# Will this change to a Trainium2 kernel pass its check?

The kernel runs 3 model parts in a row (vitl, musicgen, llama1b) on the 8 cores of one Trainium2 chip. It is written with Tile and Bass and kept as a source tree under src/, which a build step joins into one file. The check builds it, runs it in the instruction-level simulator with the race detector on, and compares the outputs with a reference. The source before the change passes.

## The change

~~~diff
--- a/src/schedule.py
+++ b/src/schedule.py
@@ -89,10 +89,9 @@
     fold.products(k, "vitl_fold", [vitl_mlp.products(v)], 3)
     consts.fill(k, 4, 2, v.wo[:, 0:512])
     vitl_attn.divide(k, v, 1)
-    vitl_attn.turn(k, v, 1, (0,))
     own[0].sums()
     k.stream.some(3, "load_w1", behind=[first.recv[1]], depth=3)
-    vitl_attn.turn(k, v, 1, (1,))
+    vitl_attn.turn(k, v, 1)
     own[0].scales()
     fold.biases(k, "vitl_fold_out", [vitl_mlp.products(v)], 3)
     vitl_mlp.prepare(k, v)
@@ -103,10 +102,12 @@
     vitl_attn.project(k, v, 1)
     x.scatter_half(second)
     own[0].low()
+    mg_prepare.source_flip(k, m)
     vitl_mlp.scale(k, v)
     consts.preload(k, F.Sigmoid)
     fold.products(k, "mg_fold", mg_prepare.products(m, "attn"), 3)
     fold.biases(k, "mg_fold_out", mg_prepare.products(m, "attn"), 3)
+    mg_prepare.source(k, m)
     own[1].open()
     consts.fill(k, 8, 2, v.wo[:, 0:512])
     vitl_mlp.up(k, v, 0)
@@ -123,9 +124,7 @@
     mg_prepare.scale(k, m, "wq", "g_a", range(4, 8))
     own[1].low()
     out[0].open()
-    mg_prepare.source_flip(k, m)
     mg_prepare.scale(k, m, "wk", "g_a", range(4))
-    mg_prepare.source(k, m)
     consts.fill(k, 3, 3, v.wo[:, 0:512])
     out[0].sums()
     k.stream.some(4, "load_w2", behind=[first.recv[1]], depth=3)
@@ -195,8 +194,8 @@
     x.scatter_half(first)
     mg_attn.peaks(k, m, 1)
     cross[0].open()
+    cross[0].sums()
     fold.products(k, "mg_fold_m", mg_prepare.products(m, "mlp"), 3)
-    cross[0].sums()
     k.stream.some(4, "load_w4", behind=[first.recv[1]], depth=3)
     cross[0].scales()
     fold.biases(k, "mg_fold_m_out", mg_prepare.products(m, "mlp"), 3)
~~~

## Review

The change moves vitl_attn.turn, mg_prepare.source_flip, mg_prepare.source and cross[0].sums within src/schedule.py. What is the order of calls in lines 1 to 80 of src/schedule.py before the change?

~~~text
$ cat -n src/schedule.py | sed -n '1,80p'
1	from concourse import mybir
2	from src.common import consts, fold
3	from src.common.core import Core
4	from src.common.exchange import Exchange
5	from src.common.ops import F
6	from src.common.stream import LARGE, Stream
7	from src.common.vectors import Gains
8	from src.common.work import Half
9	from src.llama1b import down as llama_down
10	from src.llama1b import gate as llama_gate
11	from src.llama1b import merge as llama_merge
12	from src.llama1b import rows as llama_rows
13	from src.llama1b.plan import Plan as LlamaPlan
14	from src.musicgen import attn as mg_attn
15	from src.musicgen import cross as mg_cross
16	from src.musicgen import mlp as mg_mlp
17	from src.musicgen import own as mg_own
18	from src.musicgen import prepare as mg_prepare
19	from src.musicgen.plan import Plan as MgPlan
20	from src.vitl import attn as vitl_attn
21	from src.vitl import enter as vitl_enter
22	from src.vitl import mlp as vitl_mlp
23	from src.vitl import own as vitl_own
24	from src.vitl.plan import Plan as VitlPlan
25	E = mybir.EngineType
26	def store_half(k, out, h, rows, engines=()):
27	    engines = engines or [k.nc.sync]
28	    for q in range(4):
29	        at = out[192 * h : 192 * h + 192, 256 * q : 256 * q + 256]
30	        engines[q % len(engines)].dma_start(out=at.rearrange("(r i) f -> i r f", i=24), in_=rows[32 * q : 32 * q + 24])
31	def run(tc, ins, outs):
32	    k = Core(tc, ins, outs)
33	    k.stream = Stream(k)
34	    k.half = [Half(k, h) for h in (0, 1)]
35	    v, m, l = VitlPlan(k), MgPlan(k), LlamaPlan(k)
36	    k.first, k.gains = Gains(k, "first", [*v.first, *l.gains]), Gains(k, "gains", [*v.gains, *m.gains])
37	    k.filler = m.wo[:, 0:512]
38	    k.x = Exchange(k, [l.xT, l.all, *(t for w in k.half for t in (*w.recv, w.hT, w.rows, w.rows1))])
39	    with tc.manual_schedule(engines={E.Activation, E.DVE, E.Pool, E.SP}):
40	        stages(k, v, m, l, outs)
41	    k.x.close()
42	def stages(k, v, m, l, outs):
43	    merging = llama_merge.Merging(k, l)
44	    enter(k, v, m, l)
45	    out = vitl(k, v, m, l, merging)
46	    musicgen(k, v, m, l, merging, out)
47	    llama1b(k, v, m, l, merging, outs)
48	def enter(k, v, m, l):
49	    x, (first, second) = k.x, k.half
50	    vitl_enter.load(k, v)
51	    k.first.load(k.nc.scalar)
52	    v.cols.load(k.nc.scalar)
53	    vitl_enter.load_biases(k, v)
54	    consts.build(k)
55	    mine, theirs, last = v.loads(), m.loads(), l.loads()
56	    k.stream.plan([*mine, *theirs[:9]])
57	    for both in (last[0:2], last[2:4]):
58	        k.stream.by_turns(both)
59	    k.stream.plan([*theirs[9:], *last[4:]])
60	    k.stream.some(3, "load_first")
61	    k.gains.load(k.nc.sync)
62	    consts.preload(k, F.Exp)
63	    vitl_enter.scales(k, v)
64	    k.first.spread(7)
65	    for w in k.half:
66	        vitl_enter.leave(k, v, w.h)
67	        x.normed(w)
68	    llama_merge.diagonals(k, l)
69	    consts.rest(k)
70	    v.cols.spread(6)
71	    consts.fill(k, 7, 1, v.wk[:, 0:4, :])
72	    vitl_enter.heads(k, v, 0)
73	    k.stream.some(12, "load_entry", behind=[second.hT])
74	    vitl_enter.heads(k, v, 1)
75	def vitl(k, v, m, l, merging):
76	    x, (first, second) = k.x, k.half
77	    own = [vitl_own.attention(k, v, h) for h in (0, 1)]
78	    out = [vitl_own.result(k, v, h) for h in (0, 1)]
79	    vitl_attn.peaks(k, v, 0)
80	    consts.fill(k, 8, 4, v.wk[:, 0:4, :])
~~~

Lines 1 to 80 showed the enter stage and the manual schedule over Activation, DVE, Pool and SP at line 39; the moved calls lie further on. In which order do lines 75 to 155 call turn, source_flip, source and the steps between?

~~~text
$ cat -n src/schedule.py | sed -n '80,159p'
80	    consts.fill(k, 8, 4, v.wk[:, 0:4, :])
81	    vitl_attn.divide(k, v, 0)
82	    vitl_attn.turn(k, v, 0)
83	    vitl_attn.weigh(k, v, 0)
84	    vitl_attn.project(k, v, 0)
85	    x.scatter_half(first)
86	    vitl_attn.peaks(k, v, 1)
87	    own[0].open()
88	    k.gains.spread(3)
89	    fold.products(k, "vitl_fold", [vitl_mlp.products(v)], 3)
90	    consts.fill(k, 4, 2, v.wo[:, 0:512])
91	    vitl_attn.divide(k, v, 1)
92	    vitl_attn.turn(k, v, 1, (0,))
93	    own[0].sums()
94	    k.stream.some(3, "load_w1", behind=[first.recv[1]], depth=3)
95	    vitl_attn.turn(k, v, 1, (1,))
96	    own[0].scales()
97	    fold.biases(k, "vitl_fold_out", [vitl_mlp.products(v)], 3)
98	    vitl_mlp.prepare(k, v)
99	    vitl_attn.weigh(k, v, 1)
100	    own[0].normalize()
101	    own[0].leave()
102	    x.normed(first)
103	    vitl_attn.project(k, v, 1)
104	    x.scatter_half(second)
105	    own[0].low()
106	    vitl_mlp.scale(k, v)
107	    consts.preload(k, F.Sigmoid)
108	    fold.products(k, "mg_fold", mg_prepare.products(m, "attn"), 3)
109	    fold.biases(k, "mg_fold_out", mg_prepare.products(m, "attn"), 3)
110	    own[1].open()
111	    consts.fill(k, 8, 2, v.wo[:, 0:512])
112	    vitl_mlp.up(k, v, 0)
113	    k.stream.some(7, "load_c2", behind=[first.hT])
114	    own[1].sums()
115	    vitl_mlp.down(k, v, 0, (0,))
116	    mg_prepare.scale(k, m, "wq", "g_a", range(4))
117	    vitl_mlp.down(k, v, 0, (1,))
118	    x.scatter_half(first)
119	    own[1].scales()
120	    own[1].normalize()
121	    own[1].leave()
122	    x.normed(second)
123	    mg_prepare.scale(k, m, "wq", "g_a", range(4, 8))
124	    own[1].low()
125	    out[0].open()
126	    mg_prepare.source_flip(k, m)
127	    mg_prepare.scale(k, m, "wk", "g_a", range(4))
128	    mg_prepare.source(k, m)
129	    consts.fill(k, 3, 3, v.wo[:, 0:512])
130	    out[0].sums()
131	    k.stream.some(4, "load_w2", behind=[first.recv[1]], depth=3)
132	    consts.fill(k, 2, 3, v.wo[:, 0:512])
133	    out[0].scales()
134	    consts.fill(k, 2, 3, v.wo[:, 0:512])
135	    out[0].normalize()
136	    out[0].leave()
137	    x.normed(first)
138	    mg_prepare.scale(k, m, "wk", "g_a", range(4, 8))
139	    vitl_mlp.up(k, v, 1)
140	    fold.products(k, "mg_fold_c", mg_prepare.products(m, "cross"), 3)
141	    mg_prepare.scale(k, m, "wv", "g_a")
142	    fold.biases(k, "mg_fold_c_out", mg_prepare.products(m, "cross"), 3)
143	    consts.preload(k, F.Exp)
144	    consts.fill(k, 3, 3, v.wo[:, 0:512])
145	    return out[1]
146	def musicgen(k, v, m, l, merging, out):
147	    x, (first, second) = k.x, k.half
148	    own = [mg_own.attention(k, h, v.y[h]) for h in (0, 1)]
149	    cross = [mg_own.cross(k, h) for h in (0, 1)]
150	    result = mg_own.result(k, 0)
151	    mg_attn.heads(k, m, 0)
152	    k.stream.some(7, "load_c3", behind=[first.hT])
153	    k.pool_after(first.hT)
154	    seen = x.gather_rows(6, v.y[0], first.rows, 24, hold=True)
155	    mg_attn.peaks(k, m, 0)
156	    vitl_mlp.down_pe(k, v, 1, (0,))
157	    mg_attn.divide(k, m, 0)
158	    mg_attn.turn(k, m, 0)
159	    vitl_mlp.down_out(k, v, 1, (0,))
~~~

Lines 80 to 159 showed source_flip at 126 and source at 128, which the change moves ahead of mg_prepare.scale for wq and wk, own[1] and vitl_mlp.up. Which instructions, engines, queues and tiles do mg_prepare.source_flip and source use?

~~~text
$ cat -n src/musicgen/prepare.py | sed -n '1,80p'
1	from src.common.banks import b16
2	from src.common import fold
3	from src.common.ops import F, group
4	def source_flip(k, p):
5	    nc, bank = k.nc, k.banks[2]
6	    with k.section("mg_source_flip") as s:
7	        b = b16(bank)
8	        for j in range(6):
9	            ins = nc.tensor.transpose(b[:, 128 * j : 128 * j + 128], p.mem[:, j::6], k.consts.ident[:])
10	        nc.scalar.wait_ge(s.pe.sem, s.pe(ins))
11	        s.act(nc.scalar.activation(out=p.memT[:].rearrange("p j t -> p (j t)"), in_=b[:, 0:768], func=F.Copy))
12	        s.until(s.pe, p.mem, k.consts.ident)
13	        s.until(s.act, p.memT, bank)
14	def source(k, p):
15	    nc, bank = k.nc, k.banks[2]
16	    with k.section("mg_source") as s:
17	        group(k, s, bank[:, 0:128], [(p.ck[:, j, :], p.memT[:, j, :]) for j in range(6)])
18	        n = group(k, s, bank[:, 128:256], [(p.memT[:, j, :], p.cv[:, j, :]) for j in range(6)])
19	        nc.vector.wait_ge(s.pe.sem, n)
20	        s.dve(nc.vector.tensor_copy(out=p.kT[:], in_=bank[:, 0:128]))
21	        s.dve(nc.vector.tensor_copy(out=p.v[:], in_=bank[:, 128:256]))
22	        s.dve(nc.vector.memset(p.zero[:], 0.0))
23	        s.until(s.pe, p.memT, p.ck, p.cv)
24	        s.until(s.dve, p.kT, p.v, p.zero, bank)
25	def products(p, name):
26	    return {"attn": [([p.wq, p.wk, p.wv], "b_a", p.bias, None)], "cross": [([p.cq], "b_c", p.cbias, None)], "mlp": [([p.up], "b_m", p.ubias, None)]}[name]
27	def scale(k, p, name, gain, tiles=range(8)):
28	    fold.scale(k, f"mg_scale_{name}", [getattr(p, name)], gain, tiles)
~~~

Lines 4 to 24 showed source_flip reading p.mem, writing p.memT through banks[2] on Activation, and source reading p.ck and p.cv and writing p.kT, p.v and p.zero on DVE. Where does the plan of musicgen place these tiles?

~~~text
$ cat -n src/musicgen/plan.py | sed -n '1,80p'
1	from src.common.ops import BF16, F32
2	from src.common.stream import behind_own
3	class Plan:
4	    def __init__(self, k):
5	        a, ins = k.arena, k.ins
6	        self.ins = {n.removeprefix("musicgen_"): ins[n] for n in ins if n.startswith("musicgen_")}
7	        self.wq, self.wk, self.wv, self.cq = (a.place(f"mg_{n}", f"mg_{n}", [128, 8, 128], BF16) for n in ("wq", "wk", "wv", "cq"))
8	        self.ck, self.cv = (a.place(f"mg_{n}", f"mg_{n}", [128, 6, 128], BF16) for n in ("ck", "cv"))
9	        self.wo, self.co = (a.place(f"mg_{n}", f"mg_{n}", [128, 1024], BF16) for n in ("wo", "co"))
10	        self.up = a.place("mg_up", "mg_up", [128, 8, 512], BF16)
11	        self.down = a.place("mg_down", "mg_down", [128, 4, 1024], BF16)
12	        self.mem = a.place("vitl_entry", "mem", [128, 768], BF16)
13	        self.memT = a.place("vitl_entry", "memT", [128, 6, 128], BF16)
14	        self.kT = a.place("heads", "mem_kT", [128, 128], BF16)
15	        self.v = a.place("heads", "mem_v", [128, 128], BF16)
16	        self.bias = a.place("const", "mg_bias", [128, 3], F32)
17	        self.cbias = a.place("const", "mg_cbias", [128, 1], F32)
18	        self.ubias = a.place("const", "mg_ubias", [128, 4], F32)
19	        self.zero = a.place("const", "mg_zero", [128, 1], F32)
20	        self.gains = [(n, self.ins[n][:]) for n in ("g_a", "b_a", "g_c", "b_c", "g_m", "b_m")]
21	    def loads(self):
22	        i = self.ins
23	        t = lambda n: behind_own(i[n][:, :])
24	        source = lambda n: i[n][:, :].rearrange("(p j) e -> p j e", j=6)
25	        return [(self.mem, i["mem"][:, :]), (self.ck, source("w_ck")), (self.cv, source("w_cv")),
26	                (self.wq, t("w_q")), (self.wk, t("w_k")), (self.wv, t("w_v")), (self.wo, i["w_o"][:, :]), (self.cq, t("w_cq")), (self.co, i["w_co"][:, :]),
27	                (self.up, t("w_up")), (self.down, i["w_down"][:, :].rearrange("(m p) e -> p m e", p=128))]
~~~

Lines 12 to 15 and 19 placed memT in the region vitl_entry, kT and v in the region heads and zero in const. What does the plan of vitl place in vitl_entry?

~~~text
$ cat -n src/vitl/plan.py | sed -n '1,29p'
1	from src.common.norm import Moments
2	from src.common.ops import BF16, F32
3	from src.common.stream import behind_own
4	from src.common.vectors import Columns
5	class Plan:
6	    def __init__(self, k):
7	        a, ins = k.arena, k.ins
8	        i = self.ins = {n.removeprefix("vitl_"): ins[n] for n in ins if n.startswith("vitl_")}
9	        self.wq, self.wk, self.wv = (a.place(f"vitl_{n}", f"vitl_{n}", [128, 8, 128], BF16) for n in ("wq", "wk", "wv"))
10	        self.wo = a.place("vitl_wo", "vitl_wo", [128, 1024], BF16)
11	        self.up = a.place("vitl_up", "vitl_up", [128, 8, 512], BF16)
12	        self.down = a.place("vitl_down", "vitl_down", [128, 4, 1024], BF16)
13	        entry = lambda name, shape, dtype=BF16: a.place("vitl_entry", name, shape, dtype)
14	        self.y = [a.place("vitl_y", f"vitl_y{h}", [128, 256], BF16) for h in (0, 1)]
15	        self.xown = [entry(f"xown{h}", [96, 256]) for h in (0, 1)]
16	        self.scaled = [entry(f"xscaled{h}", [128, 192], F32) for h in (0, 1)]
17	        self.b_o, self.b_down = (a.place("const", f"vitl_{n}", [4, 256], BF16) for n in ("b_o", "b_down"))
18	        self.gate = [a.place("flipT", f"vitl_gate{m}", [128, 192], F32, at=768 * m) for m in range(4)]
19	        self.moments = Moments(k, "const", "mx", 2)
20	        self.first = [("g_a", i["g_a"][:]), ("b_a", i["b_a"][:])]
21	        self.gains = [("vitl_g_m", i["g_m"][:]), ("vitl_b_m", i["b_m"][:])]
22	        self.cols = Columns(k, "vitl", [(n, i[b][:].unsqueeze(0)) for n, b in (("bq", "b_q"), ("bk", "b_k"), ("bv", "b_v"), ("bup", "b_up"))])
23	        self.bup = a.place("const", "vitl_up_bias", [128, 4], F32)
24	        self.bgate = a.place("const", "vitl_gate_bias", [128, 4], F32)
25	    def loads(self):
26	        i = self.ins
27	        t = lambda n: behind_own(i[n][:, :])
28	        return [(self.wk, t("w_k")), (self.wq, t("w_q")), (self.wv, t("w_v")), (self.wo, i["w_o"][:, :]), (self.up, t("w_up")),
29	                (self.down, i["w_down"][:, :].rearrange("(m p) e -> p m e", p=128))]
~~~

Plan lines 12 to 13 of musicgen place mem and memT after xown and xscaled. How does a section order accesses and free tiles?

~~~text
$ cat -n src/common/core.py | sed -n '1,54p'
1	from concourse import mybir
2	from src.common.arena import Arena
3	from src.common.banks import Banks
4	ENGINES = ("pe", "act", "dve", "pool", "sp")
5	SETS = 4
6	class Count:
7	    def __init__(self, sem):
8	        self.sem, self.n = sem, 0
9	    def __call__(self, ins, by=1):
10	        ins.then_inc(self.sem, by)
11	        self.n += by
12	        return self.n
13	class Section:
14	    def __init__(self, core, name):
15	        self.core, self.name, self.done, self.last = core, name, {}, []
16	        turn = core.turn % SETS
17	        core.turn += 1
18	        self.counts = self.pe, self.act, self.dve, self.pool, self.sp = [Count(s) for s in core.sets[turn]]
19	    def __enter__(self):
20	        self.guard = self.core.tc.tile_critical(name=self.name, done=self.done)
21	        self.guard.__enter__()
22	        return self
23	    def ends(self, count, *tensors):
24	        self.done.setdefault((count.sem, count.n), []).extend(t[:] for t in tensors)
25	    def until(self, count, *tensors):
26	        self.last.append((count, tensors))
27	    def rest(self, *tensors):
28	        self.last += [(count, tensors) for count in self.counts]
29	    def __exit__(self, *exc):
30	        for count, tensors in [*self.last, *((count, ()) for count in self.counts)]:
31	            if count.n:
32	                self.done.setdefault((count.sem, count.n), []).extend(t[:] for t in tensors)
33	        return self.guard.__exit__(*exc)
34	class Core:
35	    def __init__(self, tc, ins, outs):
36	        self.tc, self.nc, self.ins, self.outs = tc, tc.nc, ins, outs
37	        self.arena, self.banks = Arena(tc.nc), Banks(tc.nc)
38	        self.sets = [[tc.alloc_semaphore(f"s{i}_{e}") for e in ENGINES] for i in range(SETS)]
39	        self.turn = 0
40	    def section(self, name):
41	        return Section(self, name)
42	    def half_banks(self, h):
43	        return [self.banks.of(h, 1, i) for i in (0, 1)]
44	    def pool_after(self, tensor):
45	        g = self.nc.gpsimd
46	        with self.section("pool_after") as s:
47	            g.keepalive_nop([g.lower_ap(tensor[:])])
48	            s.pool(g.nop())
49	            s.until(s.pool, tensor)
50	    def tensors_of(self, *views, but=()):
51	        found = {v.tensor.name: v.tensor for v in (x[:] for x in views)}
52	        for t in but:
53	            found.pop(t[:].tensor.name, None)
54	        return list(found.values())
~~~

Core lines 13 to 33 showed that each section takes one of four semaphore sets by turn and hands Tile a done map of counts to tensors, so moving a section changes which sections share a set. Which pages of docs state the rules for done and the reuse of a semaphore by a later section?

~~~text
$ grep -rnE done= docs
(library or docs, not printed)
~~~

The grep pointed to docs/trainium-docs/programming-models/02-tile.md lines 118 to 160, whose line 147 says that values count from the entry so that sections may share a semaphore. What does Tile order between sections, and what does the kernel have to order itself?

~~~text
$ cat -n docs/trainium-docs/programming-models/02-tile.md | sed -n '132,172p'
(library or docs, not printed)
~~~

The page says that for a section with done= Tile puts a body instruction behind earlier work on the tensors that it accesses, raises the body's own waits on a listed semaphore by its count at entry, and holds the body's increments back until the count of the section before is complete; ordering the body's instructions against each other and listing true values are left to the kernel. source_flip and source use banks[2]. Which bank does of(h, t, head) give, and is banks[2] one of them?

~~~text
$ cat -n src/common/banks.py | sed -n '1,12p'
1	from src.common.ops import BF16, F32
2	class Banks:
3	    def __init__(self, nc):
4	        self.t = [nc.alloc_psum_tensor(f"bank{i}", [128, 512], F32) for i in range(8)]
5	    def of(self, half, tile, i):
6	        return self.t[4 * half + 2 * tile + i]
7	    def half(self, half):
8	        return self.t[4 * half : 4 * half + 4]
9	    def __getitem__(self, i):
10	        return self.t[i]
11	def b16(bank):
12	    return bank[:].bitcast(BF16)
~~~

Banks lines 4 to 10 put half 0 in t[0] to t[3], so banks[2] is of(0, 1, 0). Which lines of src/ name a bank, so that tenants between the old and the new places are known?

~~~text
$ grep -rnE banks src
src/vitl/mlp.py:27:        s.until(s.dve, p.bup, *(p.gate[m] for m in tiles), *(k.banks.half(h)[m] for m in tiles))
src/vitl/enter.py:15:    nc, m, c, bank, dve = k.nc, p.moments, k.consts, k.banks[0], k.nc.vector
src/vitl/enter.py:40:    nc, w, m, c, bank, dve = k.nc, k.half[h], p.moments, k.consts, k.banks[2 + h], k.nc.vector
src/musicgen/cross.py:11:        s.until(s.dve, w.qT, p.cbias, k.banks.of(h, 0, 1))
src/musicgen/mlp.py:12:        s.until(s.act, p.ubias, *(k.banks.half(h)[m] for m in tiles))
src/musicgen/prepare.py:1:from src.common.banks import b16
src/musicgen/prepare.py:5:    nc, bank = k.nc, k.banks[2]
src/musicgen/prepare.py:15:    nc, bank = k.nc, k.banks[2]
src/common/mix.py:1:from src.common.banks import b16
src/common/mix.py:8:            bank, n = b16(k.banks.of(w.h, t, 0)), vs[0][1]
src/common/mix.py:24:    return k.banks.of(w.h, t, 0)
src/common/mix.py:29:            bank, vs = k.banks.of(w.h, t, 1), values(t)
src/common/mix.py:58:    s.act(nc.scalar.activation(out=w.send[t][:, LEFT], in_=k.banks.of(w.h, t, 0)[0:TILE, :], func=F.Copy))
src/common/mix.py:60:    s.dve(nc.vector.tensor_copy(out=w.send[t][:, RIGHT], in_=k.banks.of(w.h, t, 1)[0:TILE, :]))
src/common/mix.py:61:    s.ends(s.act, w.send[t], k.banks.of(w.h, t, 0))
src/common/mix.py:62:    s.ends(s.dve, w.send[t], k.banks.of(w.h, t, 1))
src/common/mix.py:65:        n = group(k, s, k.banks.of(w.h, t, i)[0:TILE, :], [(lhsT, rhs[:, cols]) for lhsT, rhs in pairs])
src/common/mix.py:71:                s.act(k.nc.scalar.activation(out=w.send[t][:, cols], in_=k.banks.of(w.h, t, i)[0:TILE, :], func=F.Copy))
src/common/mix.py:72:                s.ends(s.act, k.banks.of(w.h, t, i))
src/common/owner.py:8:        self.bank, self.side = (k.banks.of(w.h, 0, i) for i in (0, 1))
src/common/owner.py:73:    nc, side = k.nc, k.banks.of(w.h, 0, 1)
src/common/core.py:3:from src.common.banks import Banks
src/common/core.py:37:        self.arena, self.banks = Arena(tc.nc), Banks(tc.nc)
src/common/core.py:42:    def half_banks(self, h):
src/common/core.py:43:        return [self.banks.of(h, 1, i) for i in (0, 1)]
src/common/mlp.py:5:        bank = k.banks.of(w.h, m // 2, m % 2)[:, 0:192]
src/common/mlp.py:15:        s.ends(s.pe, k.banks.of(w.h, t, 0), k.banks.of(w.h, t, 1))
src/common/project.py:3:    nc, bank = k.nc, k.banks.of(w.h, 0, 1)
src/common/project.py:19:            s.until(s.dve, w.hT, w.qT, w.kT, biases, k.banks.of(w.h, 0, 1))
src/common/project.py:24:            s.until(s.act, w.v, k.banks.of(w.h, 1, 1))
src/common/project.py:28:    nc, bank = k.nc, k.banks.of(w.h, 1, 1)
src/common/consts.py:91:            ins = k.nc.tensor.matmul(k.banks[bank][:], lhsT=k.consts.ident[:], rhs=rows, start=True, stop=True)
src/common/consts.py:93:        s.until(s.pe, k.consts.ident, k.banks[bank], *k.tensors_of(rows))
src/common/vectors.py:1:from src.common.banks import b16
src/common/vectors.py:19:        b = b16(k.banks[bank])
src/common/vectors.py:27:            s.until(s.dve, self.raw, self.wide, k.banks[bank])
src/common/vectors.py:50:                ins = nc.tensor.matmul(k.banks[bank][:, i : i + 1], lhsT=self.row[:, 128 * i : 128 * i + 128], rhs=k.consts.ones[:, 0:1], start=True, stop=True)
src/common/vectors.py:53:            s.dve(nc.vector.tensor_copy(out=self.wide[:], in_=k.banks[bank][:, 0:n]))
src/common/vectors.py:55:            s.until(s.dve, self.wide, k.banks[bank])
src/common/fold.py:3:    bank = k.banks[bank]
(61 lines in all)
~~~

Owner line 8 takes banks.of(h, 0, 0) and banks.of(h, 0, 1), so own[0] holds t[0] and t[1]; no owner of half 0 or 1 holds t[2]. What does turn in src/common/mix.py require of counts, tiles and the list of tiles passed to it?

~~~text
$ cat -n src/common/mix.py | sed -n '1,60p'
1	from src.common.banks import b16
2	from src.common.ops import A, F, LEFT, RIGHT, TILE, flat_tiles, group, tile
3	def turn(k, name, w, values, tiles=(0, 1)):
4	    nc = k.nc
5	    with k.section(f"{name}_turn{w.h}") as s:
6	        for t in tiles:
7	            vs = values(t)
8	            bank, n = b16(k.banks.of(w.h, t, 0)), vs[0][1]
9	            for head in (0, 1):
10	                for i in range(len(vs)):
11	                    col = (head * len(vs) + i) * TILE
12	                    ins = nc.tensor.transpose(bank[0:n, col : col + TILE], w.probs[t][:, head, n * i : n * i + n], k.consts.ident[0:TILE, 0:TILE])
13	            p, cols = s.pe(ins), 2 * len(vs) * TILE
14	            dst, src = w.flipT[t][0:n, 0:cols], bank[0:n, 0:cols]
15	            if t == 0 or w.h:
16	                nc.scalar.wait_ge(s.pe.sem, p)
17	                s.act(nc.scalar.activation(out=dst, in_=src, func=F.Copy))
18	            else:
19	                nc.vector.wait_ge(s.pe.sem, p)
20	                s.dve(nc.vector.tensor_copy(out=dst, in_=src))
21	            s.ends(s.act if t == 0 or w.h else s.dve, w.flipT[t], bank_of(k, w, t))
22	        s.until(s.pe, *(w.probs[t] for t in tiles), k.consts.ident)
23	def bank_of(k, w, t):
24	    return k.banks.of(w.h, t, 0)
25	def mix(k, name, w, values, bias, in_a_row=False, tiles=(0, 1)):
26	    nc = k.nc
27	    with k.section(f"{name}_mix{w.h}") as s:
28	        for t in tiles:
29	            bank, vs = k.banks.of(w.h, t, 1), values(t)
30	            for head in (0, 1):
31	                r = slice(64 * head, 64 * head + 64)
32	                for i, (v, n) in enumerate(vs):
33	                    col = (head * len(vs) + i) * TILE
34	                    ins = nc.tensor.matmul(bank[r, 0:TILE], lhsT=v[0:n, r], rhs=w.flipT[t][0:n, col : col + TILE], start=i == 0, stop=i == len(vs) - 1)
35	            n = s.pe(ins)
36	            src, dst = bank[:, 0:TILE], w.mixT[:, tile(t)]
37	            if in_a_row:
38	                src = src.rearrange("p (r t i) -> p r t i", r=4, t=2)
39	                dst = flat_tiles(w.mixT[:])[:, :, 4 * t : 4 * t + 4, :].rearrange("p t r i -> p r t i")
40	            if w.h:
41	                nc.scalar.wait_ge(s.pe.sem, n)
42	                s.act(nc.scalar.activation(out=dst, in_=src, func=F.Identity, bias=bias, scale=1.0))
43	            else:
44	                nc.vector.wait_ge(s.pe.sem, n)
45	                s.dve(nc.vector.tensor_scalar(out=dst, in0=src, scalar1=bias, scalar2=None, op0=A.add))
46	            s.until(s.act if w.h else s.dve, bank)
47	        s.until(s.pe, *(w.flipT[t] for t in tiles), *k.tensors_of(*(v for t in tiles for v, _ in values(t))))
48	        s.until(s.act if w.h else s.dve, w.mixT, *k.tensors_of(bias))
49	def project(k, name, w, wo, tiles=(0, 1)):
50	    with k.section(f"{name}_project{w.h}") as s:
51	        for t in tiles:
52	            send_tile(k, s, w, t, [(w.mixT[:, tile(t)], wo[:])])
53	        s.until(s.pe, w.mixT, wo)
54	def send_tile(k, s, w, t, pairs):
55	    nc = k.nc
56	    n = products(k, s, w, t, pairs)
57	    nc.scalar.wait_ge(s.pe.sem, n - 1)
58	    s.act(nc.scalar.activation(out=w.send[t][:, LEFT], in_=k.banks.of(w.h, t, 0)[0:TILE, :], func=F.Copy))
59	    nc.vector.wait_ge(s.pe.sem, n)
60	    s.dve(nc.vector.tensor_copy(out=w.send[t][:, RIGHT], in_=k.banks.of(w.h, t, 1)[0:TILE, :]))
~~~

Turn lines 6 to 22 list flipT and the bank of each tile on Activation at its own count for half 1, so one section with both tiles lists the same tensors. What does a stream load issue, on which queue, in which order, and what do behind and depth make it wait for?

~~~text
$ cat -n src/common/stream.py | sed -n '1,43p'
1	RING = 12
2	RUN = 1024
3	DEPTH = 8
4	class Stream:
5	    def __init__(self, core):
6	        self.core, self.next, self.parts = core, 0, []
7	        self.ring = [core.tc.alloc_semaphore(f"load{i}") for i in range(RING)]
8	    def plan(self, loads):
9	        self.parts += [(tensor, *part) for tensor, source in loads for part in in_runs(tensor, source)]
10	    def by_turns(self, loads):
11	        parts = [[(tensor, *part) for part in in_runs(tensor, source)] for tensor, source in loads]
12	        self.parts += [part for turn in zip(*parts) for part in turn]
13	    def some(self, n, name, behind=(), depth=DEPTH):
14	        nc, core = self.core.nc, self.core
15	        if behind:
16	            with core.section(f"{name}_behind") as s:
17	                nc.sync.keepalive_nop([nc.sync.lower_ap(t[:]) for t in behind])
18	                s.sp(nc.sync.nop())
19	                s.until(s.sp, *behind)
20	        now, self.parts = self.parts[:n], self.parts[n:]
21	        done, under_way, raised = {}, [], {}
22	        with core.tc.tile_critical(name=name, done=done):
23	            for tensor, dst, src in now:
24	                sem = self.ring[self.next % RING]
25	                self.next += 1
26	                if len(under_way) == depth:
27	                    nc.sync.wait_ge(*under_way.pop(0))
28	                nc.sync.dma_start(out=dst, in_=src).then_inc(sem, 16)
29	                raised[sem] = raised.get(sem, 0) + 16
30	                under_way.append((sem, raised[sem]))
31	                done[(sem, raised[sem])] = [t[:] for t in core.tensors_of(tensor)]
32	def behind_own(w):
33	    return w.rearrange("(q p e) c -> p q (e c)", q=4, e=2)
34	def in_runs(tensor, src):
35	    dst = tensor[:]
36	    if len(dst.shape) == 3 and dst.shape[1] == 2 * src.shape[1]:
37	        dst = dst.rearrange("p (q e) c -> p q (e c)", e=2)
38	    if len(dst.shape) == 2:
39	        return [(dst, src)]
40	    rows, cols = dst.shape[1:]
41	    step = max(1, 1024 // cols)
42	    part = lambda x, j, at: x[:, j : min(j + step, rows), at : min(at + RUN, cols)]
43	    return [(part(dst, j, at), part(src, j, at)) for j in range(0, rows, step) for at in range(0, cols, RUN)]
~~~

Stream lines 13 to 43 put loads on nc.sync by runs: 3 for load_first, then 12 for load_entry, which are wo, four of up, four of down, mem, ck and cv, ahead of both moves. The hazards weighed are bank sharing, loads and set rotation. Does the changed kernel pass the check?

## Verdict

1. The change joins two turns of half 1 behind own[0].sums, moves source_flip and source ahead of own[1].open, and puts cross[0].sums before the mg_fold_m products.
2. Banks: source_flip and source use banks[2] (prepare.py 5, 15). Owners hold only of(h,0,0) and of(h,0,1) (owner.py 8), here banks 0, 1, 4 and 5. Turn of half 1 uses 4 and 6. The fold keeps bank 3; cross[0] uses 0 and 1. The fill (consts.py 91-93) and vitl_mlp.up list their banks.
3. Loads: runs 3 + 12 (wo 1, up 4, down 4, mem, ck, cv) end with load_entry at schedule.py 73, before both places.
4. Counts: the order of sections rotates the four sets differently. For a semaphore listed in done=, Tile raises the body's own waits by the count at entry and holds the body's increments back until the count of the section before is complete (02-tile.md 157). Merged turn lists each flipT and bank at its own Activation count (mix.py 21).
5. Cross-core reuse of recv was not opened in Tile's collective code; it stays open. Set rotation weighs most and comes out ordered.

Forecast: passes.

## The check

~~~text
tile_stack_vitl_musicgen_llama1b.py: 37 modules, 1473 lines
Relative error of output 0 in the simulator: 3.860e-03
Relative error of output 1 in the simulator: 5.911e-03
Relative error of output 2 in the simulator: 6.882e-03
1 passed
~~~

## What the pass rests on

The run printed 1 passed with three relative errors below 7e-03, which matches the answer given. The order of memT between source_flip and source rests on prepare.py line 13, which lists memT and bank at the Activation count. Do preload and fill in src/common/consts.py give PE another wait on Activation between the two?

~~~text
$ cat -n src/common/consts.py | sed -n '62,93p'
62	        v.wait_ge(s.dve.sem, z)
63	        by_row = c.ident[0:TILE, 0:TILE].rearrange("p (q i) -> p i q", i=12)
64	        quads = c.ident[:].rearrange("p (q i) -> p q i", i=QUAD)
65	        own, odd = quads[:, :, 0:OWN], quads[:, :, 1:OWN:2]
66	        with nc.allow_low_precision("sums of one 1 and zeros"):
67	            s.dve(v.tensor_reduce(out=c.sel12[:, 0:12], in_=by_row, axis=X, op=A.add))
68	            for t in (0, 1):
69	                s.dve(v.tensor_reduce(out=c.sel[:, t, 12 * t : 12 * t + 12], in_=by_row, axis=X, op=A.add))
70	        n = s.dve(v.tensor_reduce(out=c.avg[:, 0:QUAD], in_=quads.rearrange("p q i -> p i q"), axis=X, op=A.add))
71	        s.dve(v.tensor_copy(out=c.comp[:].rearrange("p (q i) -> p q i", q=4), in_=own))
72	        s.dve(v.tensor_copy(out=c.odd[:].rearrange("p (q i) -> p q i", q=4), in_=odd))
73	        for e in (0, 1):
74	            rows = odd.rearrange("p (b e) i -> p e b i", e=2)[:, e].unsqueeze(1).broadcast_to([128, 2, 2, OWN // 2])
75	            s.dve(v.tensor_copy(out=c.pick[:, e, :].rearrange("p (a b i) -> p a b i", a=2, b=2)[:, :, :, 0 : OWN // 2], in_=rows))
76	        s.dve(v.tensor_copy(out=c.bias[:].rearrange("p (q i) -> p q i", q=4)[:, :, 0:OWN], in_=c.ident[0:4, 0:4].unsqueeze(2).broadcast_to([4, 4, OWN])))
77	        v.wait_ge(s.dve.sem, n)
78	        n = s.dve(v.tensor_scalar(out=c.avg[:, 0:QUAD], in0=c.avg[:, 0:QUAD], scalar1=0.25, scalar2=None, op0=A.mult))
79	        v.wait_ge(s.dve.sem, n)
80	        s.dve(v.tensor_copy(out=c.avg[:, QUAD:128].rearrange("p (q i) -> p q i", q=3), in_=c.avg[:, 0:QUAD].unsqueeze(1).broadcast_to([128, 3, QUAD])))
81	        s.until(s.pool, c.mask, c.ones, c.full)
82	        s.until(s.dve, c.ident, c.sel, c.sel12, c.pick, c.bias, c.avg, c.comp, c.odd)
83	def preload(k, func):
84	    with k.section("table") as s:
85	        s.act(k.nc.scalar.activation(out=k.consts.dummy[:, 1:2], in_=k.consts.dummy[:, 0:1], func=func))
86	        s.rest(k.consts.dummy)
87	def fill(k, n, bank, rows=None):
88	    rows = k.filler if rows is None else rows
89	    with k.section("fill") as s:
90	        for _ in range(n):
91	            ins = k.nc.tensor.matmul(k.banks[bank][:], lhsT=k.consts.ident[:], rhs=rows, start=True, stop=True)
92	        s.pe(ins)
93	        s.until(s.pe, k.consts.ident, k.banks[bank], *k.tensors_of(rows))
~~~

Lines 83 to 93 show that preload touches dummy on Activation and issues nothing on PE, and no fill stands between source_flip and source, so these lines give PE no wait on Activation between the two. Does the kernel still pass when prepare.py line 13 lists memT and bank at the PE count instead of the Activation count?

The line guards memT and banks[2] between source_flip and source, which the change sets further apart: listed at the Activation count, they make the PE matmuls of source wait until the Copy on Activation has read the bank and written memT. Listed at the PE count, they are called finished after the six transposes, while that Copy may still run. PE should then read memT, and overwrite banks[2], with nothing ordering either against Activation, and the race detector should name a RaceCondition.

~~~diff
--- a/src/musicgen/prepare.py
+++ b/src/musicgen/prepare.py
@@ -10,7 +10,7 @@
         nc.scalar.wait_ge(s.pe.sem, s.pe(ins))
         s.act(nc.scalar.activation(out=p.memT[:].rearrange("p j t -> p (j t)"), in_=b[:, 0:768], func=F.Copy))
         s.until(s.pe, p.mem, k.consts.ident)
-        s.until(s.act, p.memT, bank)
+        s.until(s.pe, p.memT, bank)
 def source(k, p):
     nc, bank = k.nc, k.banks[2]
     with k.section("mg_source") as s:
~~~

The build likely accepts the patch, and the run likely ends in a data race: a RaceCondition between the Activation copy of mg_source_flip and a PE matmul of mg_source, on memT or banks[2].

~~~text
tile_stack_vitl_musicgen_llama1b.py: 37 modules, 1473 lines
E   concourse.bass_interp.WorkerFailure: Worker process crashed during simulation: 1 (exit code 1), 2 (exit code 1), 3 (exit code 1), 4 (exit code 1), 5 (exit code 1), 6 (exit code 1), 7 (exit code 1), 8 (exit code 1)
E   Worker 1 raised RuntimeError: Attempt to read data for sbuf tensor timed_kernel/memT_195 (id: 107) accessed memory that's uninitialized [len(self.mem_ids) = 170]
E   caused by RuntimeError: in instruction I-1013: OpDebugInfo(OpDebugInfoData { op_name: None, tensorizer_id: None, filename: Some("tile_stack_vitl_musicgen_llama1b.py"), lineno: Some(24), bass_funcname: Some("common_ops__group"), kernel_name: Some("test_tile_stack_vitl_musicgen_llama1b:timed_kernel"), 
E   (The other workers' errors are in this exception's `raised`, and on stderr.)
1 failed
~~~

## Why

In src/musicgen/prepare.py, Activation's Copy in source_flip fills memT from banks[2]; the PE matmuls of source read memT and write banks[2]. Line 13 lists both at the Activation count, and by 02-tile.md later code that depends on a done= section's use of a listed tile is held until its value. With this line the changed kernel passed. With both at the PE count, reached without the Copy, worker 1 reported an uninitialized read of memT in group, which source calls. That run does not isolate banks[2]; no run isolates the merged turn or the moved cross[0].sums.

The forecast for that patch named a RaceCondition; the printed error is the uninitialized read.

To carry away: with memT and banks[2] listed at the copying engine's count, both orders of the calls passed; at the PE count, the moved order failed.

Read before the verdict: src/schedule.py:1-80, src/schedule.py:80-159, src/musicgen/prepare.py:1-80, src/musicgen/plan.py:1-80, src/vitl/plan.py:1-29, src/common/core.py:1-54, docs/trainium-docs/programming-models/02-tile.md:132-172, src/common/banks.py:1-12, src/common/mix.py:1-60, src/common/stream.py:1-43.
